# Will this change to a Trainium2 kernel pass its check?

The kernel runs 3 model parts in a row (dino, conformer, roberta) on the 8 cores of one Trainium2 chip. It is written with Tile and Bass and kept as a source tree under src/, which a build step joins into one file. The check builds it, runs it in the instruction-level simulator with the race detector on, and compares the outputs with a reference. The source before the change passes.

## The change

~~~diff
--- a/src/roberta/attention.py
+++ b/src/roberta/attention.py
@@ -3,6 +3,7 @@
 from src.common.matmul import Sums, accumulate, side_by_side
 from src.common.names import ACTF, BF16, F32, P
 from src.common.softmax import highest
+from src.common.sync import unordered
 from src.common.turn import copy, repeat, scale_shift
 from src.roberta.config import COLS, DH, DL, H, KD, KO, T, VP, col, half
 from src.roberta.traffic import send
@@ -13,7 +14,7 @@
         self.kT = k.at("acts").tile([P, 4, T], BF16, name="kT")
         self.v = k.v_tiles[layer % 2]
         self.ps, self.mT, self.pT, self.mix, self.mixT = {}, {}, {}, {}, {}
-        self.sums = [Sums(k.nc, COLS) for _ in range(2)]
+        self.sums, self.v_evacuated = [Sums(k.nc, COLS) for _ in range(2)], []
     def index(self, X, on_act):
         if self.layer:
             return X
@@ -31,7 +32,10 @@
         ps, X = self.ps["v", X], self.index(X, on_act)
         v = self.v[:, X : X + 1] if self.layer else self.v[:, bass.ds(X, 1)]
         dst = v[:, :, :, 0:DH].rearrange("p o h e -> p (o h) e")
-        copy(self.k.nc, dst, ps[:].rearrange("p (h e) -> p h e", h=H), on_act)
+        evacuated = copy(self.k.nc, dst, ps[:].rearrange("p (h e) -> p h e", h=H), on_act)
+        for other in self.v_evacuated:
+            unordered(self.k.tc, evacuated, other, "the other half")
+        self.v_evacuated.append(evacuated)
         self.k.release(ps)
     def chunk(self, name, kk, c):
         return self.k.qkv(self.layer, name, kk, slice(P * c, P * (c + 1)))
--- a/src/roberta/layer.py
+++ b/src/roberta/layer.py
@@ -38,7 +38,6 @@
     steps("dnB30 dnB31 dnB32 dnB33 fuB3 fcB0 faB2 faB3 fgB@a")
     finish_b(k, steps.norm(1, 1))
 def layers(k, send_input, beside, stores):
-    k.nc.vector.memset(k.scratch[:], 0.0)
     k.send_input, steps = send_input, None
     for layer in range(NL):
         steps = LayerSteps(k, layer, steps)
@@ -62,13 +61,13 @@
 def prefetch(k, after):
     k.params = Params(k)
     k.params.load(k.nc.gpsimd)
+    k.scratch = k.at("vectors").tile([P, 1], F32, name="scratch")
     selector(k)
     k.burst_to("w_v", 0, 0, depth=2, after=after)
 def begin(k, x_in, there, landings):
     k.enter("begin")
     k.x_in = x_in
     k.stream.hold(there)
-    k.scratch = k.at("vectors").tile([P, 1], F32, name="scratch")
     k.x_T, k.y_T = (k.at("xT").tile([P, KD, T], BF16, name=n) for n in ("x_T", "y_T"))
     k.v_tiles = [k.at("v").tile([P, 2, H, VP], BF16, name=f"v{i}") for i in range(2)]
     k.negm_tiles = [k.at("negm").tile([P, P], BF16, name=f"negm{i}") for i in range(4)]
--- a/src/roberta/params.py
+++ b/src/roberta/params.py
@@ -1,4 +1,5 @@
 from src.common.columns import BroadcastRows, Columns
+from src.common.elementwise import add
 from src.common.names import ALU, BF16, P
 from src.common.turn import copy
 from src.roberta.config import D, DL, KD, KF, NL, feat
@@ -42,6 +43,8 @@
             self.raw.broadcast(t[:], p, 3)
         self._add_raw_rows()
         self.raw.broadcast(self.in_shift[:], 0, 3)
+        self.k.nc.gpsimd.memset(self.k.scratch[:], 0.0)
+        add(self.k.nc, self.k.scratch[:], self.k.scratch[:], self.k.scratch[:], self.k.nc.gpsimd)
     def broadcast_rows(self, site, layer):
         for i, (what, p) in enumerate((("g", (64, 96)[site]), ("s", (0, 32)[site]))):
             at = (4 * layer + 2 * site + i) * 2 * D
--- a/src/roberta/steps.py
+++ b/src/roberta/steps.py
@@ -74,11 +74,11 @@
 FIRST = """
     TA0 cA0@a TA1 cA1 kA0 TA2 cA2@a TA3 cA3 kA1 kA2 kA3 KeA0@a KeA1 qA0 qA1 TB0 cB0@a TB1 cB1 qA2 TB2 cB2@a TB3 cB3 qA3
     QeA0@a QeA1 rt0
-    kB0 kB1 kB2 kB3 KeB0@a KeB1 rt1 rsA qB0 qB1 qB2 qB3 QeB1@a QeB0@a SA1 MA1 SA0 VA0 VB0 VA1 VB1 VB2 mTA1 MA0 mTA0 mcA0 SB0 MB0
-    STA0 PA0 mcA1@a VB3 VA2 VA3 VeA@a STA1 PA1 SB1 VeB PVA0 DA0 mTB0 mcB0 PVA1 xTA0 xcA0@a STB0 PB0 RA1 DA1
-    xTA1 xcA1 RA0 OA10 OA11 uA1@a OA0 OA1 uA0@a MB1 mTB1 mcB1 PVB0 STB1 PB1 DB0 xTB0 xcB0@a rsB aA1 z2 PVB1 DB1
-    RB1 z1 w14 ry z1 xTB1 xcB1@a OB10 OB11 uB1@a RB0 OB0 OB1 uB0@a gelu aA0 gA nA0 tA0 nA1 tA1 eA4@a tA2 eA0 eA6
-    eA1 eA7 eA2 eA3 upA eA5@a yA0 yA1 yA2 geA4 geA5 geA6 geA0 geA1 geA7 yA3 geA12 geA8 geA9 geA2 geA3 geA13
+    kB0 kB1 kB2 kB3 KeB0@a KeB1 rt1 rsA rsB qB0 qB1 qB2 qB3 QeB1@a QeB0@a VA0 SA1 MA1 SA0 VB0 VA1 VB1 VB2 mTA1 MA0 mTA0 mcA0
+    SB0 MB0 STA0 PA0 mcA1@a VB3 VA2 VA3 VeA@a STA1 PA1 SB1 VeB PVA0 DA0 mTB0 mcB0 PVA1 RA1 xTA0 xcA0@a STB0 PB0 DA1 RA0
+    xTA1 xcA1 OA10 OA11 uA1@a OA0 OA1 uA0@a MB1 mTB1 mcB1 PVB0 STB1 PB1 DB0 xTB0 xcB0@a z2 PVB1 DB1 aA1
+    RB1 z1 w14 xTB1 xcB1@a OB10 OB11 uB1@a RB0 OB0 OB1 uB0@a gelu aA0 gA@p nA0 tA0 nA1 tA1 eA4@a tA2 eA0 eA6
+    eA1 eA7 eA2 eA3 upA ry eA5@a yA0 yA1 yA2 geA4 geA5 geA6 geA0 geA1 geA7 yA3 geA12 geA8 geA9 geA2 geA3 geA13
     geA10 geA14 geA15 geA11
 """
 ATTENTION = """
~~~

## Review

The diff calls unordered from src.common.sync in src/roberta/attention.py, and moves k.scratch from begin to prefetch. Where is unordered defined and used across src, and which lines name scratch, v_evacuated or v_tiles?

~~~text
$ grep -rnE 'unordered|scratch|v_evacuated|v_tiles|Params\(|prefetch\(|begin\(k|def selector|params\.load|selector\(' src
src/main.py:41:        conformer_stages.prefetch(conformer, after=dino.last_hidden)
src/main.py:50:                conformer, ahead=lambda after: roberta_stages.prefetch(roberta, after),
src/dino/project.py:74:def prefetch(k):
src/dino/project.py:127:            "lp": lambda: prefetch(k),
src/dino/guard.py:31:            scratch, self.bank = self.banks = tile(0), tile(1)
src/dino/guard.py:32:            self.per_token = scratch[:, 0 : NT * 6].rearrange("p (t c) -> p t c", c=6)
src/common/sync.py:5:def unordered(tc, later, earlier, reason):
src/roberta/layer.py:14:        add(k.nc, k.scratch[:], k.scratch[:], k.scratch[:], k.nc.gpsimd)
src/roberta/layer.py:41:    k.nc.vector.memset(k.scratch[:], 0.0)
src/roberta/layer.py:62:def prefetch(k, after):
src/roberta/layer.py:63:    k.params = Params(k)
src/roberta/layer.py:64:    k.params.load(k.nc.gpsimd)
src/roberta/layer.py:65:    selector(k)
src/roberta/layer.py:67:def begin(k, x_in, there, landings):
src/roberta/layer.py:71:    k.scratch = k.at("vectors").tile([P, 1], F32, name="scratch")
src/roberta/layer.py:73:    k.v_tiles = [k.at("v").tile([P, 2, H, VP], BF16, name=f"v{i}") for i in range(2)]
src/roberta/start.py:6:def selector(k):
src/roberta/start.py:14:    for t in k.v_tiles:
src/roberta/attention.py:14:        self.v = k.v_tiles[layer % 2]
src/conformer/layer.py:15:def prefetch(c, after):
src/conformer/layer.py:59:    scale(nc, c.at("const").tile([P, 1], F32, name="scratch")[:], c.const.minus_half[:], 1.0, nc.gpsimd)
src/conformer/conv.py:5:from src.common.sync import unordered
src/conformer/conv.py:92:        unordered(c.tc, saved[i], counted[1 - i], "two banks of one tile")
~~~

The grep shows unordered defined at src/common/sync.py:5, and scratch read at src/roberta/layer.py:14. The diff adds a memset and add on k.scratch inside Params, while prefetch creates the tile only after params.load. In which method of src/roberta/params.py do the added lines fall?

~~~text
$ cat -n src/roberta/params.py | sed -n '1,70p'
1	from src.common.columns import BroadcastRows, Columns
2	from src.common.names import ALU, BF16, P
3	from src.common.turn import copy
4	from src.roberta.config import D, DL, KD, KF, NL, feat
5	from src.roberta.plan import RING
6	NORMS = ("g_a", "b_a", "g_m", "b_m")
7	INPUT = ("g_in", "b_in")
8	class Params:
9	    def __init__(self, k):
10	        self.k, self.rows = k, {}
11	        per_layer = lambda names: [(name, NL) for name in names]
12	        self.qkv = Columns(k, per_layer(("b_q", "b_k", "b_v")), "qkv", [slice(P * c, P * (c + 1)) for c in range(4)], DL)
13	        ktiles = [feat(site, kk) for site in range(2) for kk in range(KD)]
14	        self.norms = Columns(k, [*per_layer(NORMS), *((name, 1) for name in INPUT)], "norms", ktiles, D)
15	        self.up = Columns(k, [("b_up", NL * KF)], "up")
16	        for block in (self.norms, self.qkv, self.up):
17	            block.make(k.at("vectors"))
18	    def _slab(self, i, shape, name, at=0):
19	        region, first = RING[i]
20	        return self.k.arena.region(region).tile(shape, BF16, name=name, at=first + at)
21	    def load(self, eng):
22	        ins, whole = self.k.ins, lambda name, ap: [ap[:].unsqueeze(0) if name in INPUT else ap[:, :]]
23	        self.qkv.load(self._slab(1, self.qkv.rows_shape(), "qkv_rows"), eng, source=whole)
24	        self.raw = BroadcastRows(self.k, self._slab(0, [P, 4, D], "raw"))
25	        self.raw.load(0, 3, ins["b_o"][0:1, :])
26	        self.norms.load(self._slab(1, self.norms.rows_shape(), "norm_rows", 1024), eng, source=whole)
27	        for p, name in ((0, "b_a"), (32, "b_m"), (64, "g_a"), (96, "g_m")):
28	            self.raw.load(p, 0, ins[name][:, :])
29	        for p, name in zip((64, 96), INPUT):
30	            self.raw.load(p, 3, ins[name][:].unsqueeze(0))
31	        in_chunks = lambda name, ap: [ap[:, :].rearrange("l (c m) -> (l c) m", m=P)]
32	        self.up.load(self._slab(1, self.up.rows_shape(), "up_rows", 3072), eng, source=in_chunks)
33	    def _add_raw_rows(self):
34	        self.raw.load(0, 3, self.k.ins["b_in"][:].unsqueeze(0), ALU.add)
35	        self.raw.load(0, 0, self.k.ins["b_down"][:, :], ALU.add)
36	        self.raw.load(32, 0, self.k.ins["b_o"][1:NL, :], ALU.add)
37	    def broadcast_input_rows(self):
38	        self.in_gain, self.in_bias, self.in_shift = (
39	            self.k.at("in_rows").tile([P, D], BF16, name=f"in_{name}") for name in ("gain", "bias", "shift")
40	        )
41	        for t, p in ((self.in_gain, 64), (self.in_bias, 96)):
42	            self.raw.broadcast(t[:], p, 3)
43	        self._add_raw_rows()
44	        self.raw.broadcast(self.in_shift[:], 0, 3)
45	    def broadcast_rows(self, site, layer):
46	        for i, (what, p) in enumerate((("g", (64, 96)[site]), ("s", (0, 32)[site]))):
47	            at = (4 * layer + 2 * site + i) * 2 * D
48	            t = self.k.at("rows").tile([P, D], BF16, name=f"row_{what}{site}{layer}", at=at)
49	            self.raw.broadcast(t[:], p, layer)
50	            self.rows.setdefault((site, layer), []).append(t)
51	    def turn(self, bank):
52	        at, blocks = 0, (self.norms, self.qkv, self.up)
53	        for block in blocks:
54	            block.turn(bank[:, at:])
55	            at += len(block.slices) * block.pitch
56	        def store():
57	            for block in blocks:
58	                copy(self.k.nc, block.cols[:], block.turned, on_act=True)
59	        return store
60	    def of_input(self, kk):
61	        return [self.norms(name, s=KD + kk) for name in INPUT]
62	    def gain(self, site, layer, kk):
63	        return self.norms(NORMS[2 * site], layer, s=KD * site + kk)
64	    def shift(self, site, layer, kk):
65	        return self.norms(NORMS[2 * site + 1], layer, s=KD * site + kk)
~~~

The grep shows prefetch and begin in src/roberta/layer.py, the diff shows layers there, with scratch read at line 14 and cleared at line 41. What do prefetch, begin and layers do with scratch, and what does line 14 do?

~~~text
$ cat -n src/roberta/layer.py | sed -n '1,80p'
1	from src.common.elementwise import add
2	from src.common.names import BF16, F32, P
3	from src.roberta.config import D, H, KD, NL, T, VP
4	from src.roberta.norm import finish_a, finish_b
5	from src.roberta.params import Params
6	from src.roberta.start import selector, start
7	from src.roberta.steps import ATTENTION, FIRST, LayerSteps
8	from src.roberta.traffic import finish, open_block
9	def _ffn(k, steps, layer):
10	    ffn = steps.ffn
11	    if layer == 0:
12	        for row in ((0, 0), (1, 0), (0, 1), (1, 1), (0, 2), (1, 2)):
13	            k.params.broadcast_rows(*row)
14	        add(k.nc, k.scratch[:], k.scratch[:], k.scratch[:], k.nc.gpsimd)
15	    steps("rA aB0 aB1 gB nB0 nB1" if layer == 0 else "w14 rA aB0 aB1 gB@p nB0 nB1")
16	    steps("DNA0 DNA1 tB0 eB0 eB1 eB2 eB3 tB1 tB2 eB4 eB5 eB6 eB7 DNA2")
17	    ffn.up(1, range(0, 2))
18	    steps("DNA3 fuA0 fuA1 w12 rB" if layer == 0 else "DNA3 fuA0 fuA1 rB")
19	    ffn.up(1, range(2, 4))
20	    if layer:
21	        steps("w6")
22	    ffn.up_pipeline(1, range(4, 9))
23	    steps("faA0 faA1 fgA@p fnA0 fnA1 frA@p")
24	    ffn.up(1, range(9, 10))
25	    ffn.up_pipeline(1, range(10, 15))
26	    ffn.up(1, range(15, 16))
27	    steps("exp dnB0 dnB1 dnB2 dnB3 fuB0 ftA0 feA0 feA1 feA2 feA3 ftA1 ftA2 feA4@a feA5@a feA6@a feA7@a dnB20 dnB21 dnB22 dnB23 fuB2")
28	    steps("dnB30 dnB31 dnB32 dnB33")
29	def _ffn_last(k, steps):
30	    steps("rA aB0 aB1 gB@p nB0 nB1")
31	    steps("dnA0 dnA1 dnA2 dnA3 fuA0 tB0 eB0 eB1 eB2 eB3 tB1 tB2 eB4 eB5 eB6 eB7")
32	    steps("dnA10 dnA11 dnA12 dnA13 fuA1 rB faA0 faA1 fgA@p")
33	    finish_a(k, steps.norm(1, 0))
34	    steps.ffn.up(1, range(0, 1))
35	    steps.ffn.up_pipeline(1, range(1, 15))
36	    steps.ffn.up(1, range(15, 16))
37	    steps("sqrt dnB0 dnB1 dnB2 dnB3 fuB0 dnB20 dnB21 dnB22 dnB23 fuB2 fzB0")
38	    steps("dnB30 dnB31 dnB32 dnB33 fuB3 fcB0 faB2 faB3 fgB@a")
39	    finish_b(k, steps.norm(1, 1))
40	def layers(k, send_input, beside, stores):
41	    k.nc.vector.memset(k.scratch[:], 0.0)
42	    k.send_input, steps = send_input, None
43	    for layer in range(NL):
44	        steps = LayerSteps(k, layer, steps)
45	        if layer == 0:
46	            start(k)
47	            steps(FIRST)
48	            beside(k.out_rows[:])
49	            k.enter("first")
50	        else:
51	            if layer == 1:
52	                k.enter("rest")
53	            k.banks.reorder()
54	            after_B, after_A, warm = ("w18", "w18", "z2") if layer == 1 else ("w16", "w12", "z3")
55	            steps(ATTENTION.format(after_A=after_A, after_B=after_B, warm=warm))
56	        if layer == NL - 1:
57	            stores()
58	        if layer < NL - 1:
59	            _ffn(k, steps, layer)
60	        else:
61	            _ffn_last(k, steps)
62	def prefetch(k, after):
63	    k.params = Params(k)
64	    k.params.load(k.nc.gpsimd)
65	    selector(k)
66	    k.burst_to("w_v", 0, 0, depth=2, after=after)
67	def begin(k, x_in, there, landings):
68	    k.enter("begin")
69	    k.x_in = x_in
70	    k.stream.hold(there)
71	    k.scratch = k.at("vectors").tile([P, 1], F32, name="scratch")
72	    k.x_T, k.y_T = (k.at("xT").tile([P, KD, T], BF16, name=n) for n in ("x_T", "y_T"))
73	    k.v_tiles = [k.at("v").tile([P, 2, H, VP], BF16, name=f"v{i}") for i in range(2)]
74	    k.negm_tiles = [k.at("negm").tile([P, P], BF16, name=f"negm{i}") for i in range(4)]
75	    for X in range(2):
76	        k.u[0, X] = k.u[1, X] = k.at("u").tile([P, D], BF16, name=f"u{X}")
77	    open_block(k, landings)
~~~

The grep places unordered at src/common/sync.py:5 with parameters later and earlier. The diff calls it on the two V evacuations. What does the function remove?

~~~text
$ cat -n src/common/sync.py | sed -n '1,40p'
1	from concourse import mybir
2	SYNC = mybir.DependencyInfo(mybir.DependencyClass.Sync, mybir.DependencyReason.DATA)
3	def follow(tc, later, earlier, reason):
4	    tc.add_manual_dep(later.ins, earlier.ins.name, SYNC, reason=reason)
5	def unordered(tc, later, earlier, reason):
6	    tc.declare_no_dep(later.ins, earlier.ins, reason=reason)
7	def apart(tc, inst, group, reason):
8	    tc.declare_no_dep(inst.ins, group=group, reason=reason)
9	    tc.add_to_no_dep_group(group, inst.ins)
10	class Count:
11	    def __init__(self, program, name):
12	        self.sem, self.n = program.semaphore(name), 0
13	    def mark(self, inst):
14	        inst.then_inc(self.sem, 1)
15	        self.n += 1
16	        return self.n
17	class Waits:
18	    def __init__(self, engine):
19	        self.engine, self.seen = engine, {}
20	    def reach(self, count, n):
21	        if n > self.seen.get(count, 0):
22	            self.engine.wait_ge(count.sem, n)
23	            self.seen[count] = n
24	class SideJobs:
25	    def __init__(self, program, pe, dve):
26	        self.pe, self.dve, self.n, self.open = pe, dve, 0, False
27	        self.filled, self.stored = Count(program, "side_filled"), Count(program, "side_stored")
28	    def do(self, matmuls, store, own_bank=False):
29	        for _ in self.in_pieces((matmuls,), store, own_bank):
30	            pass
31	    def in_pieces(self, pieces, store, own_bank=False):
32	        if not own_bank:
33	            self.pe.reach(self.stored, self.n)
34	        pieces, self.open = [*pieces], True
35	        for piece in pieces[:-1]:
36	            piece()
37	            yield
38	        self.open = False
39	        self.filled.mark(pieces[-1]())
40	        self.n += 1
~~~

The diff changes evacuate code near line 32 of src/roberta/attention.py, where V is written at a dynamic index in layer 0. What writes v, and at which index?

~~~text
$ cat -n src/roberta/attention.py | sed -n '1,80p'
1	import concourse.bass as bass
2	from src.common.elementwise import add, multiply
3	from src.common.matmul import Sums, accumulate, side_by_side
4	from src.common.names import ACTF, BF16, F32, P
5	from src.common.softmax import highest
6	from src.common.turn import copy, repeat, scale_shift
7	from src.roberta.config import COLS, DH, DL, H, KD, KO, T, VP, col, half
8	from src.roberta.traffic import send
9	class Attention:
10	    def __init__(self, k, layer):
11	        self.k, self.layer = k, layer
12	        self.qT = k.at("acts").tile([P, 4, T], BF16, name="qT")
13	        self.kT = k.at("acts").tile([P, 4, T], BF16, name="kT")
14	        self.v = k.v_tiles[layer % 2]
15	        self.ps, self.mT, self.pT, self.mix, self.mixT = {}, {}, {}, {}, {}
16	        self.sums = [Sums(k.nc, COLS) for _ in range(2)]
17	    def index(self, X, on_act):
18	        if self.layer:
19	            return X
20	        own = self.k.program.index("scalar" if on_act else "vector")
21	        return own.other if X else own.side
22	    def tokens(self, X, on_act):
23	        return half(X) if self.layer else bass.ds(self.index(X, on_act) * P, P)
24	    def v_mm(self, X, kks=range(KD)):
25	        k = self.k
26	        if kks[0] == 0:
27	            self.ps["v", X] = k.bank([P, DL])
28	        x, w = lambda kk: k.x_T[:, kk, half(X)], lambda kk: k.qkv(self.layer, "w_v", kk, slice(0, DL))
29	        k.last_pe = accumulate(k.nc, self.ps["v", X][:], x, w, kks, first=kks[0] == 0, last=kks[-1] == KD - 1)
30	    def v_evac(self, X, on_act):
31	        ps, X = self.ps["v", X], self.index(X, on_act)
32	        v = self.v[:, X : X + 1] if self.layer else self.v[:, bass.ds(X, 1)]
33	        dst = v[:, :, :, 0:DH].rearrange("p o h e -> p (o h) e")
34	        copy(self.k.nc, dst, ps[:].rearrange("p (h e) -> p h e", h=H), on_act)
35	        self.k.release(ps)
36	    def chunk(self, name, kk, c):
37	        return self.k.qkv(self.layer, name, kk, slice(P * c, P * (c + 1)))
38	    def qk_mm(self, name, X, chunks=range(4)):
39	        k = self.k
40	        for c in chunks:
41	            g, i = divmod(c, 2)
42	            if i == 0:
43	                self.ps[name, X, g] = k.bank([P, 2, P])
44	            ps = self.ps[name, X, g]
45	            w, x = lambda kk: self.chunk(name, kk, c), lambda kk: k.x_T[:, kk, half(X)]
46	            k.last_pe = accumulate(k.nc, ps[:, i, :], w, x, range(KD))
47	    def qk_piece(self, name, X, q):
48	        k = self.k
49	        if q == 0:
50	            for g in range(2):
51	                self.ps[name, X, g] = k.bank([P, 2, P])
52	        slots = [self.ps[name, X, g][:, i, :] for g in range(2) for i in range(2)]
53	        for kk in (2 * q, 2 * q + 1):
54	            w, x = lambda kk, c: self.chunk(name, kk, c), lambda kk: k.x_T[:, kk, half(X)]
55	            k.last_pe = side_by_side(k.nc, slots, 2, w, x, kk, range(KD))
56	    def qk_evac(self, name, X, g, on_act):
57	        k, ps = self.k, self.ps[name, X, g]
58	        dst, bias = (self.qT, "b_q") if name == "w_q" else (self.kT, "b_k")
59	        cs, qkv, tokens = slice(2 * g, 2 * g + 2), k.params.qkv, self.tokens(X, on_act)
60	        if on_act:
61	            for i in range(2):
62	                c = 2 * g + i
63	                scale_shift(k.nc, dst[:, c, tokens], ps[:, i, :], None, qkv(bias, self.layer, s=c), on_act)
64	        else:
65	            both = repeat(qkv.cols[:, cs, qkv.at[bias] + self.layer], P)
66	            add(k.nc, dst[:, cs, tokens], ps[:], both)
67	        k.release(ps)
68	    def scores(self, X, g):
69	        k = self.k
70	        s = self.ps["s", X, g] = k.bank([P, 2, 2, T], n=2)
71	        for pair in range(2):
72	            for par in range(2):
73	                rows = slice(64 * par, 64 * (par + 1))
74	                c = 2 * g + pair
75	                k.mm(s[:, par, pair, :], self.qT[rows, c, half(X)], self.kT[rows, c, :], True, True)
76	    def row_max(self, X, g):
77	        s, m = self.ps["s", X, g], self.k.negm_tiles[2 * X + g]
78	        highest(self.k.nc, m[:, 0:4], s[:].rearrange("p a b r -> p (a b) r"), negate=True)
79	        copy(self.k.nc, m[:, 64:68], m[:, 0:4])
80	        self.k.release(s)
~~~

Line 14 of layer.py reuses scratch on gpsimd, and attention.py line 34 writes V at the dynamic index of line 32 in layer 0. Three hazards: V readers losing one evacuation, reordered FIRST steps upsetting banks or waits, and scratch being moved. What reads V in the remainder of attention.py?

~~~text
$ cat -n src/roberta/attention.py | sed -n '81,140p'
81	    def max_T(self, X, g):
82	        k = self.k
83	        ps = self.ps["mT", X, g] = k.bank([P, P], BF16)
84	        k.transpose(ps[:], k.negm_tiles[2 * X + g][:], k.const.ident[:])
85	    def max_T_evac(self, X, g, on_act):
86	        k, ps = self.k, self.ps["mT", X, g]
87	        t = self.mT[X, g] = k.at("small").tile([P, P], BF16, name="mT", tag="mT")
88	        copy(k.nc, t[:], ps[:], on_act)
89	        k.release(ps)
90	    def probs_mm(self, X, g):
91	        k = self.k
92	        st = self.ps["st", X, g] = k.bank([P, 2, 2, 2, P], n=2)
93	        for pair in range(2):
94	            for par in range(2):
95	                rows = slice(64 * par, 64 * (par + 1))
96	                shift = self.mT[X, g][rows, :].unsqueeze(1).to_broadcast([64, 2, P])
97	                k.mm(st[:, par, pair, :, :], k.sel[rows, 2 * par + pair, :], shift, True, False)
98	            for kc in range(2):
99	                for par in range(2):
100	                    rows = slice(64 * par, 64 * (par + 1))
101	                    c = 2 * g + pair
102	                    k.mm(st[:, par, pair, kc, :], self.kT[rows, c, half(kc)], self.qT[rows, c, half(X)], False, kc == 1)
103	    def probs_exp(self, X, g):
104	        k, st = self.k, self.ps["st", X, g]
105	        p = self.pT[X, g] = k.at("prob").tile([P, 2, 2, 2, P], BF16, name="pT", tag="pT")
106	        flat = lambda t: t[:].rearrange("p a b c q -> p (a b c q)")
107	        k.nc.scalar.activation(flat(p), flat(st), ACTF.Exp, scale=0.125)
108	        k.release(st)
109	    def values(self, X, g):
110	        k = self.k
111	        ps = self.ps["pv", X, g] = k.bank([P, 4, VP])
112	        for i in range(4):
113	            pair, par = divmod(i, 2)
114	            p, v = lambda kc: self.pT[X, g][:, par, pair, kc, :], lambda kc: self.v[:, kc, 4 * g + i, 0 : DH + 1]
115	            k.last_pe = accumulate(k.nc, ps[:, i, 0 : DH + 1], p, v, range(2))
116	    def divide(self, X, g):
117	        k, nc = self.k, self.k.nc
118	        ps = self.ps["pv", X, g]
119	        mix = self.mix[X, g] = k.at("small").tile([P, 256], BF16, name="mix", tag="mix")
120	        rec = k.at("small").tile([P, 4], F32, name="rec", tag="rec")
121	        nc.vector.reciprocal(rec[:], ps[:, :, DH])
122	        multiply(nc, mix[:].rearrange("p (h e) -> p h e", h=4), ps[:, :, 0:DH], repeat(rec[:], DH))
123	        k.release(ps)
124	    def mix_T(self, X, g):
125	        k = self.k
126	        if X not in self.mixT:
127	            self.mixT[X] = k.at("small").tile([P, KO, P], BF16, name="mixT", tag="mixT")
128	        ps = self.ps["xT", X, g] = k.bank([P, 2, P], BF16)
129	        for j in range(2):
130	            k.transpose(ps[:, j, :], self.mix[X, g][:, P * j : P * (j + 1)], k.const.ident[:])
131	    def mix_T_evac(self, X, g, on_act):
132	        k, ps = self.k, self.ps["xT", X, g]
133	        for j in range(2):
134	            bias = k.params.qkv("b_v", self.layer, s=2 * g + j)
135	            scale_shift(k.nc, self.mixT[X][:, 2 * g + j, :], ps[:, j, :], None, bias, on_act)
136	        k.release(ps)
137	    def o_residual(self, X, ch):
138	        k, sums = self.k, self.sums[X]
139	        self.ps["o", X, ch] = k.bank([P, 512])
140	        sums.begin(ch, self.ps["o", X, ch])
~~~

Lines 109-115 show values reading both kc halves of V through PE with no explicit wait, so its ordering comes from Tile. Does the library or its stubs say what declare_no_dep does to a later reader of the same tile when two writers overlap?

~~~text
$ grep -rnE 'declare_no_dep|no_dep|NoDep' lib/concourse
(library or docs, not printed)
~~~

The grep pointed to declaration stubs in lib/concourse/tile_rust.pyi lines 703-717 and gave no meaning for later readers. Does a page in docs say how readers wait after two overlapping writers whose mutual dependency is waived, or how dynamic offsets are tracked?

~~~text
$ grep -rnE 'no_dep|last writer|[Tt]ransitiv|dynamic (offset|slice|index)|DynSlice|supersede|overlap.*writ|writ.*overlap|evicts?' docs
(library or docs, not printed)
~~~

The grep pointed to docs/trainium-docs/programming-models/02-tile.md line 327, which warns that waiving the dependency on a tile write can remove waits that other accesses had. What exactly does that passage say about readers after two waived writers?

~~~text
$ cat -n docs/trainium-docs/programming-models/02-tile.md | sed -n '316,332p'
(library or docs, not printed)
~~~

Line 327 of 02-tile.md warns that a waived dependency on a tile write can take waits away from other accesses too, so the waits of values for V stay open. Which steps in src/roberta/steps.py map to the V evacuations, values and probs, and on which engines?

~~~text
$ cat -n src/roberta/steps.py | sed -n '18,95p'
18	        return self if self.ffn.started or self.prev is None else self.prev
19	    def step(self, kind, X, n, engine):
20	        k, att, ffn, on_act = self.k, self.att, self.ffn, engine == "a"
21	        if kind in TABLES:
22	            return k.nc.scalar.preload_act_table(TABLES[kind])
23	        if kind in ("a", "g", "n", "t", "e", "r", "fa", "fz", "fc", "fg", "fn", "ft", "fe", "fr"):
24	            site = int(kind[0] == "f")
25	            owner = self.ffn_side() if site else self
26	            return self.norm_step(owner.norm(site, X), kind[-1], n, on_act, engine)
27	        return {
28	            "w": lambda: k.burst(n, after=k.last_pe),
29	            "z": lambda: k.warm_bank(n),
30	            "T": lambda: input_T(k, X, n),
31	            "c": lambda: input_T_read(k, X, n, on_act),
32	            "k": lambda: att.qk_piece("w_k", X, n),
33	            "q": lambda: att.qk_piece("w_q", X, n),
34	            "rt": lambda: rows_times_gain(k, n),
35	            "rs": lambda: start_residual(k, X),
36	            "ry": lambda: output_rows(k),
37	            "V": lambda: att.v_mm(X, (2 * n, 2 * n + 1)),
38	            "Ve": lambda: att.v_evac(X, on_act),
39	            "K": lambda: att.qk_mm("w_k", X, (n,)),
40	            "Q": lambda: att.qk_mm("w_q", X, (n,)),
41	            "Ke": lambda: att.qk_evac("w_k", X, n, on_act),
42	            "Qe": lambda: att.qk_evac("w_q", X, n, on_act),
43	            "S": lambda: att.scores(X, n),
44	            "M": lambda: att.row_max(X, n),
45	            "mT": lambda: att.max_T(X, n),
46	            "mc": lambda: att.max_T_evac(X, n, on_act),
47	            "ST": lambda: att.probs_mm(X, n),
48	            "P": lambda: att.probs_exp(X, n),
49	            "PV": lambda: att.values(X, n),
50	            "D": lambda: att.divide(X, n),
51	            "xT": lambda: att.mix_T(X, n),
52	            "xc": lambda: att.mix_T_evac(X, n, on_act),
53	            "R": lambda: att.o_residual(X, n),
54	            "O": lambda: att.o_mm(X, n // 10, n % 10),
55	            "u": lambda: att.o_send(X, n, on_act),
56	            "up": lambda: ffn.up_first(X),
57	            "y": lambda: ffn.up_second(X, n),
58	            "ge": lambda: ffn.gelu_four(X, *divmod(n, 4)),
59	            "dn": lambda: ffn.down_mm(X, n // 10, range(4 * (n % 10), 4 * (n % 10) + 4)),
60	            "DN": lambda: ffn.down_both(X, range(4 * n, 4 * n + 4)),
61	            "fu": lambda: self.ffn_side().ffn.down_send(X, n),
62	        }[kind]()
63	    def norm_step(self, norm, kind, n, on_act, engine):
64	        return {
65	            "e": lambda: norm.evacuate(n, on_act),
66	            "r": lambda: norm.residual(self.k.nc.gpsimd if engine == "p" else self.k.nc.vector),
67	            "a": lambda: norm.add(n),
68	            "z": lambda: norm.sum(n),
69	            "c": lambda: norm.count(n),
70	            "g": lambda: norm.aggregate_last() if on_act else norm.aggregate(engine == "p"),
71	            "n": lambda: norm.normalize(n),
72	            "t": lambda: norm.transpose(n),
73	        }[kind]()
74	FIRST = """
75	    TA0 cA0@a TA1 cA1 kA0 TA2 cA2@a TA3 cA3 kA1 kA2 kA3 KeA0@a KeA1 qA0 qA1 TB0 cB0@a TB1 cB1 qA2 TB2 cB2@a TB3 cB3 qA3
76	    QeA0@a QeA1 rt0
77	    kB0 kB1 kB2 kB3 KeB0@a KeB1 rt1 rsA qB0 qB1 qB2 qB3 QeB1@a QeB0@a SA1 MA1 SA0 VA0 VB0 VA1 VB1 VB2 mTA1 MA0 mTA0 mcA0 SB0 MB0
78	    STA0 PA0 mcA1@a VB3 VA2 VA3 VeA@a STA1 PA1 SB1 VeB PVA0 DA0 mTB0 mcB0 PVA1 xTA0 xcA0@a STB0 PB0 RA1 DA1
79	    xTA1 xcA1 RA0 OA10 OA11 uA1@a OA0 OA1 uA0@a MB1 mTB1 mcB1 PVB0 STB1 PB1 DB0 xTB0 xcB0@a rsB aA1 z2 PVB1 DB1
80	    RB1 z1 w14 ry z1 xTB1 xcB1@a OB10 OB11 uB1@a RB0 OB0 OB1 uB0@a gelu aA0 gA nA0 tA0 nA1 tA1 eA4@a tA2 eA0 eA6
81	    eA1 eA7 eA2 eA3 upA eA5@a yA0 yA1 yA2 geA4 geA5 geA6 geA0 geA1 geA7 yA3 geA12 geA8 geA9 geA2 geA3 geA13
82	    geA10 geA14 geA15 geA11
83	"""
84	ATTENTION = """
85	    fuB3 VA0 QA2 {after_B} QA0 KA2 VA1 KA0 VA2 QA1 KA1 QA3 QeA0@a faB0 faB2 faB3 fgB@p fnB0 ftB0 fnB1 VA3 ftB1 feB4@a
86	    KA3 ftB2 frB@p feB5@a KeA1@a feB0 feB1 VB0 feB2 feB3 feB6 feB7 KB2 KB3 VeA KB0 KB1 QeA1 KeB1 VB1 SA1 KeA0@a
87	    KeB0@a MA1 SA0 MA0 VB2 RA0 QB0 QB1 QeB0@a VB3 VeB@a mTA1 mTA0 mcA0 mcA1@a SB0 MB0 STA0 PA0 STA1 PA1 QB2 mTB0
88	    mcB0 PVA0 DA0 QB3 QeB1@a PVA1 DA1 xTA0 xcA0@a STB0 PB0 SB1 xTA1 xcA1 OA0 RA1 OA1 uA0@a OA10 OA11 uA1@a MB1
89	    mTB1 mcB1 PVB0 DB0 STB1 PB1 aA0 {after_A} RB1 xTB0 xcB0@a z1 PVB1 DB1 {warm} xTB1 xcB1@a RB0 aA1 gA@p nA0 nA1
90	    OB10 OB11 uB1@a gelu OB0 OB1 tA0 tA1 tA2 eA0 uB0 eA1 eA6 eA2 eA7 eA4@a eA5@a eA3 upA yA0 geA0 geA1 geA2 geA3
91	    yA1 geA4 yA2 geA8 geA9 geA5 geA10 yA3 geA11 geA6 geA7 geA12 geA13 geA14 geA15
92	"""
~~~

Lines 77-78 put VeA on ACT and VeB on DVE in layer 0, PA0 before VeA, and PVA0 right after VeB. PVA0 might still reach VeA through its PSUM bank. Where are bank, release, copy's return and the vectors region defined, and who calls broadcast_input_rows?

~~~text
$ grep -rnE 'def (bank|release|copy|warm_bank|reorder|take|free|turn)\b|class .*Banks|"vectors"|vectors=|broadcast_input_rows|self\.banks =|k\.bank\(|return nc\.(vector|scalar)|return .*(tensor_copy|activation)\(' src
src/main.py:51:                spread=lambda: roberta.params.broadcast_input_rows(), columns=lambda bank: roberta.params.turn(bank),
src/dino/units.py:138:        return nc.vector.tensor_scalar_add(out, turned[rows], bias)
src/dino/layer.py:44:def release(k):
src/dino/project.py:52:    return nc.vector.tensor_copy(k.kq2[lo, 0 : NC * P], k.qk2[hi, 0 : NC * P])
src/dino/guard.py:25:        self.k, self.banks = k, None
src/dino/guard.py:31:            scratch, self.bank = self.banks = tile(0), tile(1)
src/dino/attention.py:47:    return k.nc.vector.tensor_copy(k.gotB[E:P, 0::2, :], k.gotB[0:E, 1::2, :])
src/dino/attention.py:65:        return k.nc.vector.tensor_copy(k.v[:, lo:hi, h0 : h0 + n, 0:E], sums.rearrange("p t (h e) -> p t h e", e=E))
src/dino/attention.py:72:    def turn(self):
src/dino/ln1.py:46:    def turn(self):
src/dino/ln1.py:47:        self.banks = [self.k.at("turned").tile([P, 8, P], BF16, name=f"turned{i}")[:, :, 0 : self.n] for i in range(2)]
src/common/sync.py:46:        self.program, self.banks = program, banks
src/common/turn.py:8:def copy(nc, out, src, on_act=False):
src/common/turn.py:12:        return nc.scalar.activation(out, src, func, bias=shift, scale=1.0 if gain is None else gain)
src/common/turn.py:14:        return nc.vector.tensor_scalar(out, src, shift, None, ALU.add)
src/common/turn.py:15:    return nc.vector.tensor_scalar(out, src, gain, shift, ALU.mult, ALU.add)
src/common/turn.py:27:    def turn(self, bank, tiles):
src/common/norm.py:60:    return nc.vector.tensor_scalar(out=out, in0=x, scalar1=mean, scalar2=rstd, op0=ALU.subtract, op1=ALU.mult)
src/common/arena.py:73:class Banks:
src/common/arena.py:78:    def take(self, shape, dtype=F32, n=1):
src/common/arena.py:86:    def release(self, t):
src/common/arena.py:88:    def reorder(self):
src/common/columns.py:24:    def turn(self, bank):
src/common/columns.py:32:        return self.layer.nc.vector.tensor_copy(self.cols[:], self.turned)
src/common/elementwise.py:11:    return nc.vector.scalar_tensor_tensor(out=out, in0=a, scalar=scale, in1=b, op0=ALU.mult, op1=ALU.add)
src/common/elementwise.py:13:    return nc.vector.scalar_tensor_tensor(out=out, in0=a, scalar=shift, in1=b, op0=ALU.add, op1=ALU.mult)
src/common/elementwise.py:15:    return nc.vector.scalar_tensor_tensor(out=out, in0=a, scalar=mean, in1=b, op0=ALU.subtract, op1=ALU.mult)
src/common/softmax.py:5:    return nc.vector.tensor_reduce(out=out, in_=scores, axis=AXIS.X, op=ALU.max, negate=negate)
src/common/softmax.py:7:    return nc.vector.tensor_reduce(out=out, in_=scores, axis=AXIS.X, op=ALU.min)
src/common/softmax.py:21:        return self.nc.scalar.activation(out, self.scores[j], ACTF.Exp, bias=bias, scale=self.factor, accum_out=total)
src/roberta/params.py:17:            block.make(k.at("vectors"))
src/roberta/params.py:37:    def broadcast_input_rows(self):
src/roberta/params.py:51:    def turn(self, bank):
src/roberta/norm.py:39:        self.ps[kks[-1]] = bank = k.bank([P, len(kks), P], BF16)
src/roberta/layer.py:71:    k.scratch = k.at("vectors").tile([P, 1], F32, name="scratch")
src/roberta/start.py:20:    ps = k.x_ps[X, q] = k.bank([P, 2, P], BF16)
src/roberta/plan.py:14:    ("vectors", 2560, 1280, "conformer.mlp2", "rest"),
src/roberta/plan.py:43:        self.banks = Banks(self.at("any"))
src/roberta/plan.py:52:    def warm_bank(self, n):
src/roberta/attention.py:27:            self.ps["v", X] = k.bank([P, DL])
(61 lines in all)
~~~

The grep placed Banks at src/common/arena.py:73-88, vectors at plan.py:14 from conformer.mlp2 to rest, and the scratch use in the spread of main.py:51; copy's return was not shown and stays open. Which bank does take hand to PVA0, so which release precedes it?

~~~text
$ cat -n src/common/arena.py | sed -n '60,100p'
60	                a2, b2 = self.span(other)
61	                meet = other.first < row.first + row.size and a2 <= b and a <= b2
62	                assert not meet, f"{row.region} and {other.region} meet at byte {other.first}"
63	    def enter(self, stage):
64	        assert self.stages.index(stage) >= self.now, stage
65	        self.now = self.stages.index(stage)
66	    def check_stage(self, row):
67	        a, b = self.span(row)
68	        assert a <= self.now <= b, f"{row.region} is asked for a tile in {self.stages[self.now]}"
69	    def region(self, name):
70	        if name not in self.regions:
71	            self.regions[name] = Region(self, self.rows[name])
72	        return self.regions[name]
73	class Banks:
74	    def __init__(self, region):
75	        self.region = region
76	        self.free = list(range(8))
77	        self.held = {}
78	    def take(self, shape, dtype=F32, n=1):
79	        starts = [b for b in self.free if n == 1 or (b % 2 == 0 and b + 1 in self.free)]
80	        first = min(starts, key=lambda b: max(self.free.index(b + i) for i in range(n)))
81	        for i in range(n):
82	            self.free.remove(first + i)
83	        t = self.region.tile(shape, dtype, name=f"b{first}", at=first * BANK)
84	        self.held[id(t)] = (t, range(first, first + n))
85	        return t
86	    def release(self, t):
87	        self.free.extend(self.held.pop(id(t))[1])
88	    def reorder(self):
89	        ((_, (held,)),) = self.held.values()
90	        self.free.sort(key=lambda b: (b // 2 != held // 2, b))
~~~

In layer 0, Banks.take hands out the free bank longest released, so PVA0 likely gets the bank freed by mcA0, before VeA; that adds no order. Tile's own tracking, copy's return and the banks of rt, rs and ry stayed unread. Does the detector report PE reading V against the ACT evacuation?

## Verdict

1. The change waives the dependency between the two V evacuations, moves scratch and its clearing earlier, and reorders FIRST.
2. Scratch: plan.py:14 opens vectors from conformer.mlp2 to rest; main.py:50-51 names prefetch as ahead and broadcast_input_rows as spread. The tile likely exists before its memset, and both added instructions run on gpsimd. The order inside that conformer code was not read.
3. Reordered steps: in layer 0, Banks.take (arena.py:78-85) picks the bank longest released. Two-bank requests for scores and probs likely still find pairs with VA0 held earlier. Whether rt, rs and ry take banks was not read, so this is open but weighs less.
4. V: in layer 0, attention.py:32 writes at a register index, so Tile likely cannot tell the halves apart. Before, VeB likely waited for VeA, so that the wait of values on VeB likely covered both.
5. Now VeA on ACT and VeB on DVE are unordered (sync.py:5-6). Line 327 of 02-tile.md says that such a waiver on a tile write can drop waits of other accesses.
6. values (attention.py:109-115) reads both halves. PVA0 needs PA0, which stands before VeA on ACT (steps.py:78). STA1 needs mcA1, also before VeA. The bank of PVA0 likely comes from mcA0. None of these covers VeA; PA1 follows it, but PVA0 does not need PA1; PVA1 does.
7. Whether Tile keeps VeA as a second writer was not shown. The heaviest risk is that PVA0 waits for VeB alone: likely a data race on V.

Forecast: data race.

## The check

~~~text
tile_stack_dino_conformer_roberta_b.py: 49 modules, 3615 lines
E   concourse.bass_interp.WorkerRaceCondition: Worker process crashed during simulation: 1 (exit code 1), 2 (exit code 1), 3 (exit code 1), 4 (exit code 1), 5 (exit code 1), 6 (exit code 1), 7 (exit code 1), 8 (exit code 1)
E   Worker 1 raised bass_rust.RaceCondition: Single-core race (core 0)
E   READ(v0_16852) without proper synchronization with prior op WRITE(v0_16852) which is Activation instruction #349, but this READ is only synchronized with Activation instructions through #348.
E   Prior Instruction I-17160 : ACT TensorCopy wait:S[PE_88]>=3151 out=[dt.bfloat16@v0_16852_set:R[Activation_tmp_41035][[1056, 128], [66, 8], [1, 64]]] in=[dt.float32@b5_17098_set:[[512, 128], [1, 512]]]  update:S[Activation_88]++1 layer=timed_kernel
E   Current Instruction I-17183 :  PE Matmult wait:S[DVE_88]>=427 out=[dt.float32@b1_17182_set:[[264, 128], [1, 65]]] in=[dt.bfloat16@v0_16852_set:[[1056, 128], [1, 65]], dt.bfloat16@pT_17150_set:[[1024, 128], [1, 128]]] start_tensor_calc=True stop_tensor_calc=False tile_size=(128, 128) tile_position=(0, 0) ldweights=False  layer=timed_kernel
E   Prior WRITE AP: PhysicalAccessPattern(ap=[[1056, 128], [66, 8], [1, 64]], offset=0, dtype=dt.bfloat16, dynamic_ap_info=None, memref='v0_16852', memsetref='v0_16852_set', shape_register=None, bass_ap=None)
E   Current READ AP: PhysicalAccessPattern(ap=[[1056, 128], [1, 65]], offset=0, dtype=dt.bfloat16, dynamic_ap_info=None, memref='v0_16852', memsetref='v0_16852_set', shape_register=None, bass_ap=None)
E   Shadow view of prior WRITE:3081
E   Shadow view of current READ:3091
E   Prior Instruction Traceback:
E     File "test_sim_stack_dino_conformer_roberta_b.py", line 1161, in test_tile_stack_dino_conformer_roberta_b
E       _rtest()
E     File "test_sim_stack_dino_conformer_roberta_b.py", line 867, in test_tile_stack_dino_conformer_roberta_b
E       _ret = tile_stack_dino_conformer_roberta_b_kernel(tc, ins, outs)
E     File "src/main.py:55, in tile_stack_dino_conformer_roberta_b_kernel
E       roberta_layer__layers(
E     File "src/roberta/layer.py:46, in roberta_layer__layers
E       steps(roberta_steps__FIRST)
E     File "src/common/steps.py:7, in __call__
E       self.step(kind, "AB".find(half) if half else 0, int(index or 0), engine)
E     File "src/roberta/steps.py:27, in step
E       return {
E     File "src/roberta/steps.py:38, in <lambda>
E       "Ve": lambda: att.v_evac(X, on_act),
E     File "src/roberta/attention.py:35, in v_evac
E       evacuated = common_turn__copy(self.k.nc, dst, ps[:].rearrange("p (h e) -> p h e", h=roberta_config__H), on_act)
E     File "src/common/turn.py:9, in common_turn__copy
E       return (nc.scalar.copy if on_act else nc.vector.tensor_copy)(out, src)
E   Current Instruction Traceback:
E     File "test_sim_stack_dino_conformer_roberta_b.py", line 1161, in test_tile_stack_dino_conformer_roberta_b
E       _rtest()
E     File "test_sim_stack_dino_conformer_roberta_b.py", line 867, in test_tile_stack_dino_conformer_roberta_b
E       _ret = tile_stack_dino_conformer_roberta_b_kernel(tc, ins, outs)
E     File "src/main.py:55, in tile_stack_dino_conformer_roberta_b_kernel
E       roberta_layer__layers(
E     File "src/roberta/layer.py:46, in roberta_layer__layers
E       steps(roberta_steps__FIRST)
E     File "src/common/steps.py:7, in __call__
E       self.step(kind, "AB".find(half) if half else 0, int(index or 0), engine)
E     File "src/roberta/steps.py:27, in step
...
E     File "src/common/matmul.py:4, in common_matmul__accumulate
E       mm = nc.tensor.matmul(out, lhs(k), rhs(k), start=first and k == ks[0], stop=last and k == ks[-1], **how)
E   caused by RuntimeError: in instruction I-17183: OpDebugInfo(OpDebugInfoData { op_name: None, tensorizer_id: None, filename: Some("tile_stack_dino_conformer_roberta_b.py"), lineno: Some(241), bass_funcname: Some("common_matmul__accumulate"), kernel_name: Some("test_tile_stack_dino_conformer_roberta_b:timed_kernel"), 
E   (The other workers' errors are in this exception's `raised`, and on stderr.)
1 failed
~~~

## Finding the cause

The output says yes: PE matmul I-17183 in core 0 reads v0 while synchronized with Activation only through 348, one before the VeA copy 349, and waits on DVE alone. Where does src call follow and unordered?

~~~text
$ grep -rnE 'follow\(|unordered\(|apart\(|def accumulate|accumulate\(|v_evacuated' src
src/dino/down.py:42:        accumulate(k.nc, self.accs[tile], weight, lambda f: hidden[:, f, :], range(FT), first=half == 0, last=half == 1)
src/dino/project.py:31:    accumulate(k.nc, bias_sum(k, col), src, ba, range(KT), first=first, last=False, skip_group_check=True)
src/dino/project.py:59:        accumulate(k.nc, self.acc, lambda j: k.w_qkv[:, j, at : at + P], lambda j: h[:, j, :], range(KT))
src/dino/project.py:70:        accumulate(k.nc, self.acc, lambda j: h[:, j, :], lambda j: k.w_qkv[:, j, COL_V:], js, first, last)
src/dino/guard.py:84:    accumulate(nc, o, lambda j: probT[:, j, :], v, range(NT))
src/dino/guard.py:97:        accumulate(nc, bank[:, 0:HD], lhs, lambda j: k.w_qkv[:, j, COL_V:], range(KT))
src/dino/ln1.py:30:                follow(k.tc, dma, after, "keep the DMA queues free for the chunk exchange")
src/dino/gate_up.py:13:        accumulate(
src/dino/gate_up.py:50:    follow(k.tc, first, k.last_hidden, "DVE is busy with LN2 and the first hidden tiles before")
src/dino/oproj.py:17:        accumulate(
src/dino/oproj.py:33:    accumulate(k.nc, out, lambda m: k.const.ones[:], lambda m: src[:, m, :], range(KT))
src/common/sync.py:3:def follow(tc, later, earlier, reason):
src/common/sync.py:5:def unordered(tc, later, earlier, reason):
src/common/sync.py:7:def apart(tc, inst, group, reason):
src/common/stream.py:67:                follow(self.tc, dma, self.sent[-room], reason)
src/common/stream.py:70:                    follow(self.tc, dma, first, reason)
src/common/rows.py:46:                        apart(tc, dma, group, "rows or columns of their own")
src/common/matmul.py:2:def accumulate(nc, out, lhs, rhs, ks, first=True, last=True, **how):
src/common/matmul.py:14:        mm = accumulate(nc, slot, lambda k: lhs(k, j), rhs, ks)
src/common/matmul.py:38:        return accumulate(self.nc, self.acc[i], lhs, lambda k: rhs(k, cols), ks, first, last)
src/roberta/attention.py:17:        self.sums, self.v_evacuated = [Sums(k.nc, COLS) for _ in range(2)], []
src/roberta/attention.py:30:        k.last_pe = accumulate(k.nc, self.ps["v", X][:], x, w, kks, first=kks[0] == 0, last=kks[-1] == KD - 1)
src/roberta/attention.py:36:        for other in self.v_evacuated:
src/roberta/attention.py:37:            unordered(self.k.tc, evacuated, other, "the other half")
src/roberta/attention.py:38:        self.v_evacuated.append(evacuated)
src/roberta/attention.py:50:            k.last_pe = accumulate(k.nc, ps[:, i, :], w, x, range(KD))
src/roberta/attention.py:119:            k.last_pe = accumulate(k.nc, ps[:, i, 0 : DH + 1], p, v, range(2))
src/roberta/ffn.py:33:        k.last_pe = accumulate(k.nc, out, up, y, ks, **how)
src/conformer/mlp.py:36:                mm = accumulate(c.nc, dst[i % 2][m], lambda k: self.up(k, m), lambda k: self.h[j][:, k, :], range(NT))
src/conformer/mlp.py:60:            return accumulate(nc, acc(job), hid, lambda k: self.down(k, cols), range(QT))
src/conformer/conv.py:41:        accumulate(c.nc, acc_of(m), lambda j: u[:, m, j : j + P], lambda j: c.diag[:, j * NT + m, :], range(TAPS))
src/conformer/conv.py:92:        unordered(c.tc, saved[i], counted[1 - i], "two banks of one tile")
src/conformer/attention.py:42:        accumulate(c.nc, o, lambda kk: c.v_recv[:, kk, :], lambda kk: self.pT[j][:, kk, :], range(CORES))
~~~

The grep shows follow used on DMAs and on a DVE instruction, and unordered elsewhere in conformer/conv.py line 92; it did not show what accumulate returns. How does accumulate issue and return its matmuls, so that each PE read of V can be given a wait?

~~~text
$ cat -n src/common/matmul.py | sed -n '1,40p'
1	from src.common.names import P
2	def accumulate(nc, out, lhs, rhs, ks, first=True, last=True, **how):
3	    for k in ks:
4	        mm = nc.tensor.matmul(out, lhs(k), rhs(k), start=first and k == ks[0], stop=last and k == ks[-1], **how)
5	    return mm
6	def side_by_side(nc, slots, per_bank, lhs, rhs, k, ks):
7	    for j, slot in enumerate(slots):
8	        mm = nc.tensor.matmul(
9	            slot, lhs(k, j), rhs(k), start=k == ks[0] and j % per_bank == 0, stop=k == ks[-1], skip_group_check=True
10	        )
11	    return mm
12	def one_by_one(nc, slots, lhs, rhs, ks):
13	    for j, slot in enumerate(slots):
14	        mm = accumulate(nc, slot, lambda k: lhs(k, j), rhs, ks)
15	    return mm
16	def bank_slices(tiles, n, per):
17	    out = []
18	    for t in tiles:
19	        for bank in range(t.shape[1] // 512):
20	            out += [t[:, bank * 512 + i * n : bank * 512 + (i + 1) * n] for i in range(per)]
21	    return out
22	def warm(nc, const, acc, n):
23	    for _ in range(n):
24	        mm = nc.tensor.matmul(acc, const.zeros[:, 0:P], const.zeros[:], start=True, stop=True)
25	    return mm
26	class Sums:
27	    def __init__(self, nc, groups):
28	        self.nc, self.groups, self.acc, self.empty = nc, groups, {}, set()
29	    def cols(self, i):
30	        lo, n = self.groups[i]
31	        return slice(lo, lo + n)
32	    def begin(self, i, bank):
33	        self.acc[i] = bank[:, 0 : self.groups[i][1]]
34	        self.empty.add(i)
35	    def add(self, i, lhs, rhs, ks=(0,), last=False):
36	        cols, first = self.cols(i), i in self.empty
37	        self.empty.discard(i)
38	        return accumulate(self.nc, self.acc[i], lhs, lambda k: rhs(k, cols), ks, first, last)
39	    def add_rows(self, i, scale, *tiles, last=False):
40	        return self.add(i, lambda j: scale[:], lambda j, cols: tiles[j][:, cols], range(len(tiles)), last)
~~~

start.py line 14 loops over v_tiles, as the first grep showed. If it writes V before the two evacuations, the waiver could also take the wait of VeB on that write. What does the loop write, and on which engine?

~~~text
$ cat -n src/roberta/start.py | sed -n '1,50p'
1	import concourse.bass as bass
2	from src.common.elementwise import add, multiply
3	from src.common.names import BF16, P
4	from src.common.turn import repeat, scale_shift
5	from src.roberta.config import D, DH, VP, feat, half
6	def selector(k):
7	    k.sel = k.at("sel").tile([P, 4, P], BF16, name="sel")
8	    for par in range(2):
9	        rows = slice(64 * par, 64 * (par + 1))
10	        k.nc.vector.tensor_copy(k.sel[rows, :, :], repeat(k.const.ident[rows, 64 * par : 64 * par + 4], P))
11	def start(k):
12	    nc = k.nc
13	    k.burst(22)
14	    for t in k.v_tiles:
15	        nc.gpsimd.memset(t[:, :, :, DH:VP], 1.0)
16	    for t in k.negm_tiles:
17	        nc.gpsimd.memset(t[:], 0.0)
18	    k.warm_bank(5)
19	def input_T(k, X, q):
20	    ps = k.x_ps[X, q] = k.bank([P, 2, P], BF16)
21	    for j in range(2):
22	        k.transpose(ps[:, j, :], k.x_in[:, X, feat(1, 2 * q + j)], k.const.ident[:])
23	def input_T_read(k, X, q, on_act):
24	    for j in range(2):
25	        gain, shift = k.params.of_input(2 * q + j)
26	        scale_shift(k.nc, k.x_T[:, 2 * q + j, half(X)], k.x_ps[X, q][:, j, :], gain, shift, on_act)
27	    k.release(k.x_ps[X, q])
28	def rows_times_gain(k, i):
29	    if i == 0:
30	        k.scaled_rows = k.at("out_rows").tile([P, 2, D], BF16, name="scaled_rows")
31	    multiply(k.nc, k.scaled_rows[:, i, :], k.x_in[:, i, :], k.params.in_gain[:])
32	def start_residual(k, X):
33	    res, index = k.at("res").tile([P, D], BF16, name="res", tag="res"), k.program.index("vector")
34	    rows = k.scaled_rows[:, bass.ds(index.other if X else index.side, 1), :].rearrange("p o d -> p (o d)")
35	    add(k.nc, res[:], rows, k.params.in_shift[:])
36	    k.res[0, X] = res
37	def output_rows(k):
38	    k.out_rows = k.at("out_rows").tile([P, D], BF16, name="out_rows")
39	    add(k.nc, k.out_rows[:], k.scaled_rows[:, 0, :], k.params.in_bias[:])
40	    k.send_input(k.out_rows[:])
~~~

The race named in the output is between VeA and the first read of values. Do the other workers in check.log report a RaceCondition as well?

~~~text
$ grep -rnE 'READ\(|WRITE\(|RaceCondition|Prior Instruction I-|Current Instruction I-' check.log
33:bass_rust.RaceCondition: Single-core race (core 2)
105:bass_rust.RaceCondition: Single-core race (core 1)
177:bass_rust.RaceCondition: Single-core race (core 0)
249:bass_rust.RaceCondition: Single-core race (core 3)
321:bass_rust.RaceCondition: Single-core race (core 4)
393:bass_rust.RaceCondition: Single-core race (core 5)
465:bass_rust.RaceCondition: Single-core race (core 6)
537:bass_rust.RaceCondition: Single-core race (core 7)
605:E   concourse.bass_interp.WorkerRaceCondition: Worker process crashed during simulation: 1 (exit code 1), 2 (exit code 1), 3 (exit code 1), 4 (exit code 1), 5 (exit code 1), 6 (exit code 1), 7 (exit code 1), 8 (exit code 1)
606:E   Worker 1 raised bass_rust.RaceCondition: Single-core race (core 0)
607:E   READ(v0_16852) without proper synchronization with prior op WRITE(v0_16852) which is Activation instruction #349, but this READ is only synchronized with Activation instructions through #348.
609:E   Prior Instruction I-17160 : ACT TensorCopy wait:S[PE_88]>=3151 out=[dt.bfloat16@v0_16852_set:R[Activation_tmp_41035][[1056, 128], [66, 8], [1, 64]]] in=[dt.float32@b5_17098_set:[[512, 128], [1, 512]]]  update:S[Activation_88]++1 layer=timed_kernel
610:E   Current Instruction I-17183 :  PE Matmult wait:S[DVE_88]>=427 out=[dt.float32@b1_17182_set:[[264, 128], [1, 65]]] in=[dt.bfloat16@v0_16852_set:[[1056, 128], [1, 65]], dt.bfloat16@pT_17150_set:[[1024, 128], [1, 128]]] start_tensor_calc=True stop_tensor_calc=False tile_size=(128, 128) tile_position=(0, 0) ldweigh
~~~

follow calls add_manual_dep with the Sync class and the name of the earlier instruction.

~~~text
$ grep -rnE add_manual_dep docs/trainium-docs/programming-models/02-tile.md
(library or docs, not printed)
~~~

matmul.py lines 3-5 show that accumulate returns its last matmul; start.py line 15 sets DH:VP alone to 1.0; check.log shows eight workers raising a RaceCondition. Does a dependency of each values matmul on both evacuations cure the race?

The message names a read of v0 by PE matmul I-17183 of values against the write of VeA, Activation instruction 349; the read was synchronized with Activation only through 348 and waited on DVE. In layer 0 attention.py writes V at a register index, and before the change VeB likely waited for VeA, so one wait on the last writer covered both. The new unordered call in v_evac removed that link, and values likely keeps its wait on VeB alone. PA0 and mcA1 stand before VeA in FIRST, so they do not order it before PVA0. The cure keeps the evacuations parallel and gives each matmul of values a Sync dependency on both copies.

~~~diff
--- a/src/roberta/attention.py
+++ b/src/roberta/attention.py
@@ -3,7 +3,7 @@
 from src.common.matmul import Sums, accumulate, side_by_side
 from src.common.names import ACTF, BF16, F32, P
 from src.common.softmax import highest
-from src.common.sync import unordered
+from src.common.sync import follow, unordered
 from src.common.turn import copy, repeat, scale_shift
 from src.roberta.config import COLS, DH, DL, H, KD, KO, T, VP, col, half
 from src.roberta.traffic import send
@@ -116,7 +116,10 @@
         for i in range(4):
             pair, par = divmod(i, 2)
             p, v = lambda kc: self.pT[X, g][:, par, pair, kc, :], lambda kc: self.v[:, kc, 4 * g + i, 0 : DH + 1]
-            k.last_pe = accumulate(k.nc, ps[:, i, 0 : DH + 1], p, v, range(2))
+            for kc in range(2):
+                k.last_pe = accumulate(k.nc, ps[:, i, 0 : DH + 1], p, v, (kc,), first=kc == 0, last=kc == 1)
+                for evacuated in self.v_evacuated:
+                    follow(k.tc, k.last_pe, evacuated, "both halves of V")
     def divide(self, X, g):
         k, nc = self.k, self.k.nc
         ps = self.ps["pv", X, g]
~~~

The build likely accepts the added dependencies, PVA0 likely waits for the ACT and the DVE evacuation, and the race on v0 likely disappears. The check likely passes; a remaining risk is a second lost wait that the first race hid, for example on a PSUM bank read by an evacuation.

~~~text
tile_stack_dino_conformer_roberta_b.py: 49 modules, 3618 lines
Relative error of output 0 in the simulator: 2.994e-03
Relative error of output 1 in the simulator: 5.297e-03
Relative error of output 2 in the simulator: 7.194e-03
1 passed
~~~

The fix was run again with one part left out at a time (lines of the changed kernel):
- src/roberta/attention.py:6: needed; without it: E   NameError: name 'follow' is not defined
- src/roberta/attention.py:119: needed; without it: E   concourse.bass_interp.WorkerRaceCondition: Worker process crashed during simulation: 1 (exit code 1), 2 (exit code 1), 3 (exit code 1), 4 (exit code 1), 5 (exit code 1), 8 (exit code 1)

## Why

In layer 0, v_evac (src/roberta/attention.py) writes the two halves of V at register indices, VeA on ACT and VeB on DVE; the change waives the dependency between the copies. Line 327 of 02-tile.md warns that declare_no_dep from or onto a tile write can also remove other accesses' waits. In the failed run, PE matmul I-17183 of values waited on DVE and read v0 while synchronized with Activation only through 348; the VeA copy was 349. With each values matmul Sync-dependent on both copies the kernel passed, waiver kept; without the edit at line 119 WorkerRaceCondition returned. No run dropped the waiver alone or restored the old FIRST alone, so their shares are not isolated.

In these runs, reads of V held without the waiver, and with it when the values matmuls depended on both copies; without those dependencies it raced.

Read before the verdict: src/roberta/params.py:1-70, src/roberta/layer.py:1-80, src/common/sync.py:1-40, src/roberta/attention.py:1-80, src/roberta/attention.py:81-140, docs/trainium-docs/programming-models/02-tile.md:316-332, src/roberta/steps.py:18-95, src/common/arena.py:60-100.
